# Will this change to a Trainium2 kernel pass its check?

The kernel runs 3 model parts in a row (ditxl, bertb, codegen350) on the 8 cores of one Trainium2 chip. It is written with Tile and Bass and kept as a source tree under src/, which a build step joins into one file. The check builds it, runs it in the instruction-level simulator with the race detector on, and compares the outputs with a reference. The source before the change passes.

## The change

~~~diff
--- a/src/bertb/ff.py
+++ b/src/bertb/ff.py
@@ -2,15 +2,15 @@
 from src.common.norm_t import Norm, affine, center, copies, mean_pe, scaled, variance
 from src.common.stream import RING
 from src.bertb import config as c
-UP, DOWN, STATS = (3, 0, 1), (4, 5), (6, 7)
+UP, DOWN, STATS = (0, 3, 1), (4, 5), (6, 7)
 PER = c.HC // 3
 def up(k):
     t, s, pe, act = k.t, k.s, k.pe, k.act
     pe.wait_ge(s.rows_u, 16)
     at = lambda q, i: k.bank(UP[q])[:, c.L * i : c.L * i + c.L]
     for q in range(3):
-        if q == 2:
-            pe.wait_ge(s.up_act, 9)
+        if q:
+            pe.wait_ge(s.up_act, 7 + q)
         for i in range(PER):
             m = PER * q + i
             pe.matmul(at(q, i), t.b_up[:], t.ident[: c.HC, m : m + 1].to_broadcast([c.HC, c.L]), start=i == 0, stop=False, skip_group_check=True)
--- a/src/bertb/out.py
+++ b/src/bertb/out.py
@@ -1,11 +1,10 @@
 from src.common import exchange
 from src.common.kernel import BF
 from src.bertb import config as c
-BANK = 2
-def rows(k):
+def rows(k, bank):
     t, s, pe, act = k.t, k.s, k.pe, k.act
     pe.wait_ge(s.bd_dve, 11)
-    ps = k.bank(BANK, dt=BF)[: c.L, : c.D]
+    ps = k.bank(bank, dt=BF)[: c.L, : c.D]
     for f in range(c.KC):
         last = pe.transpose(ps[:, 128 * f : 128 * f + 128], t.b_y[:, f, :], t.ident[:])
     last.then_inc(s.br_pe, 1)
--- a/src/codegen350/ff.py
+++ b/src/codegen350/ff.py
@@ -6,7 +6,7 @@
     t, s, pe = k.t, k.s, k.pe
     ps = k.bank(HID)[:, : 4 * c.B].rearrange("p (m b) -> p m b", m=4)
     if first == 0:
-        pe.wait_ge(s.late_f, 32)
+        pe.wait_ge(s.late_u, 16)
     for m in range(first, last_chunk):
         for j in range(c.KC):
             last = pe.matmul(ps[:, m, :], t.c_wup[:, j, 128 * m : 128 * m + 128], t.c_hT[:, j, :], start=j == 0, stop=j == c.KC - 1)
--- a/src/codegen350/load.py
+++ b/src/codegen350/load.py
@@ -9,14 +9,13 @@
     return tile[:], src.rearrange("b h (p two) e -> (h p) b (two e)", two=2)
 def keys(k, i):
     issue(k, c.KEYS[i], [piece(k, "k_past", i, (k.t.c_k0, k.t.c_k1, k.t.c_k2, k.t.c_k3)[i])])
-COUNTS = {"late_v": 96}
+COUNTS = {"late_f": 16, "late_v": 96}
 def qkv(k):
     for i, n in enumerate("qkv"):
         k.sp.dma_start(k.t.c_wqkv[:, i], k.ins["codegen350_w_" + n].rearrange("(k p) n -> p k n", p=128)).then_inc(k.s.late_q, 16)
-def ff(k):
-    for n in ("up", "down"):
-        dst = k.t.c_wup if n == "up" else k.t.c_wdn
-        k.sp.dma_start(dst[:], k.ins["codegen350_w_" + n].rearrange("(k p) n -> p k n", p=128)).then_inc(k.s.late_f, 16)
+def ff(k, i):
+    dst, name = ((k.t.c_wup, "w_up"), (k.t.c_wdn, "w_down"))[i]
+    k.sp.dma_start(dst[:], k.ins["codegen350_" + name].rearrange("(k p) n -> p k n", p=128)).then_inc((k.s.late_u, k.s.late_f)[i], 16)
 def values(k, i):
     k.sp.dma_start(*piece(k, "v_past", i, (k.t.c_v0, k.t.c_v1, k.t.c_v2, k.t.c_v3)[i])).then_inc(k.s.late_v, 16)
 def out(k):
--- a/src/common/sems.py
+++ b/src/common/sems.py
@@ -11,5 +11,5 @@
 CODEGEN350 = (
     "rows_c cr_pe cr_dve ck_pe ck_act ck_dve x_hand_c cl_pe cl_dve cl_act cq_pe cq_dve cq_act cs_pe cs_dve cs_act cf_pe cf_act cf_dve x_part x_out"
 ).split()
-NAMES = ["su_pool", "su_fix", "enda", "got0", "end", "got1", "end2", "late_q", "late_f", "late_v", "sent", "sent_h2", "sent_ff", "sent0", "own0", "sent1", "own1", "at_pe", "at_max", "at_row", "at_exp", "at_pv", "at_mix", *DITXL, *BERTB, *CODEGEN350, *STREAM]
+NAMES = ["su_pool", "su_fix", "enda", "got0", "end", "end2", "late_q", "late_u", "late_f", "late_v", "sent", "sent_h2", "sent_ff", "sent0", "own0", "sent1", "own1", "at_pe", "at_max", "at_row", "at_exp", "at_pv", "at_mix", *DITXL, *BERTB, *CODEGEN350, *STREAM]
 
--- a/src/plan.py
+++ b/src/plan.py
@@ -41,10 +41,10 @@
 assert received_end <= EARLY_AT + 2 * 6912 and k0_end <= MIDDLE_AT and weights_end <= k0_at and over_wo_end <= ff_at and k1_end <= ff_at + 10368
 assert c_acts_end <= k2_at and acts_end <= FIRST_AT, (c_acts_end - k2_at, acts_end - FIRST_AT)
 assert FREE >= 0, FREE
-LOADED = {"late_v": {"c_v0", "c_v1", "c_v2", "c_v3", "c_wo"}}
-LATE = LOADED["late_v"]
-NEW = {"c_nmax", "c_mrow", "c_ps", "c_dd", "c_u", "c_mix", "c_part", "b_out"}
+LOADED = {"late_f": {"c_wdn"}, "late_v": {"c_v0", "c_v1", "c_v2", "c_v3", "c_wo"}}
+LATE = LOADED["late_f"] | LOADED["late_v"]
+NEW = {"c_nmax", "c_mrow", "c_ps", "c_dd", "c_u", "c_mix", "c_part"}
 SUM = {"c_part", "c_pr", "c_blk", "c_y", "ident"}
 FIRST = {n for n, *_ in PLAN} - LATE - NEW - SUM | {"ident"}
-SECOND = NEW | LATE | {"c_sb", "c_nm", "c_p", "c_xm", "c_z", "c_v", "c_hid", "c_wdn", "c_hrow", "c_fr", "c_bdn", "ones", "ident", "b_y"}
+SECOND = NEW | LATE | {"c_sb", "c_nm", "c_p", "c_xm", "c_z", "c_v", "c_hid", "c_hrow", "c_fr", "c_bdn", "ones", "ident"}
 
--- a/src/schedule.py
+++ b/src/schedule.py
@@ -49,27 +49,29 @@
     down.down(k, 0, 6, 9)
     down.total(k, 0, 0), bqkv.hand_over(k, 0)
     down.total(k, 0, 1), bqkv.hand_over(k, 1)
-    for m in range(3):
+    for m in range(2):
         up.late(k, m, m + 1), up.gelu(k, 1, m, m + 1)
     k.act.preload_act_table_set("natural_log_exp_and_others")
 def bertb(k):
     bqkv.products(k), bqkv.empty(k)
     bheads.run(k, lambda: (down.total(k, 0, 2), boproj.residual(k)))
     boproj.send_mix(k, 8)
+    up.late(k, 2, 3)
+    k.pe.wait_ge(k.s.up_act, 6)
     up.late(k, 3, 1)
     k.pe.wait_ge(k.s.at_mix, 8)
     keys.turns(k, 0, (0, 4, 5))
     keys.turned(k, k.pe, 3)
     boproj.project(k)
+    k.pe.wait_ge(k.s.up_act, 7)
     up.late(k, 4, 2, 0, 4)
     boproj.ln_start(k)
     up.late(k, 4, 2, 4)
     boproj.ln_end(k)
-    k.pe.wait_ge(k.s.up_act, 8)
-    warm(k, 3, 3)
+    warm(k, 0, 6)
     rot.ranks(k), rot.masks(k)
     k.act.preload_act_table(ACT.Gelu_apprx_tanh)
-    up.gelu(k, 1, 3, 1), up.gelu(k, 1, 4, 2)
+    up.gelu(k, 1, 2, 3), up.gelu(k, 1, 3, 1), up.gelu(k, 1, 4, 2)
     ff.up(k), ff.residual(k)
     k.act.preload_act_table_set("natural_log_exp_and_others")
     keys.turns(k, 3, (6, 7))
@@ -90,16 +92,18 @@
     keys.turns(k, 8, (4,))
     k.pe.wait_ge(k.s.cr_dve, rot.COLUMNS)
     keys.turns(k, 9, (5,))
-    keys.turned(k, k.pe, 7)
-    keys.turns(k, 10, (6, 7))
-    keys.turned(k, k.pe, 12)
+    bout.rows(k, 3)
+    keys.turned(k, k.pe, 10)
     down.residual(k, 1)
 def codegen350(k):
     cqkv.ln_start(k)
     down.down(k, 1, 7, 9)
     cqkv.ln_end(k)
+    k.pe.wait_ge(k.s.dn_dve, 18)
+    k.pe.wait_ge(k.s.br_act, 1)
+    keys.turns(k, 10, (1, 2))
     k.pe.wait_ge(k.s.cr_dve, rot.ROT)
-    k.pe.wait_ge(k.s.dn_dve, 18)
+    keys.turned(k, k.pe, 12)
     cqkv.products(k)
     k.act.preload_act_table(ACT.Gelu_apprx_tanh)
     cff.up(k, 0, 2)
@@ -113,10 +117,8 @@
 def codegen350_end(k):
     scores.maximum(k)
     k.pe.wait_ge(k.s.ro_act, 4)
-    bout.rows(k)
     scores.exps(k)
     cff.share_start(k)
-    k.pe.wait_ge(k.s.br_act, 1)
     scores.values(k)
     cff.share(k)
 def program(k):
@@ -128,7 +130,7 @@
                 for out, src in pairs:
                     nc.sync.dma_start(out, src)
     used = lambda names: [v[:] for n, v in vars(t).items() if n in names]
-    first = {(s.enda, 1): used(FIRST) + [k.psum[:]], (s.got0, 1): [k.y0[:, :]]}
+    first = {(s.enda, 1): used(FIRST) + [k.psum[:]], (s.got0, 1): [k.y0[:, :], k.y1[:, :]]}
     for n, tensors in LOADED.items():
         first[getattr(s, n), COUNTS[n]] = used(tensors)
     with tc.tile_critical(name="layers", done=first):
@@ -141,13 +143,12 @@
         k.dve.wait_ge(s.ck_act, 6)
         k.dve.memset(t.c_nm[:], 0.0).then_inc(s.enda, 1)
         exchange.wait_rank0(k.sp, [s.x_y0_0, s.x_y0_1], 2, s.sent0, s.own0)
+        exchange.wait_rank0(k.sp, [s.x_y1_0], 1, s.sent1, s.own1)
         k.sp.nop().then_inc(s.got0, 1)
-    store((k.outs[0][:, :], k.y0[:, :]))
-    with tc.tile_critical(name="codegen350", done={(s.end, 1): used(SECOND) + [k.psum[:]], (s.got1, 1): [k.y1[:, :]]}):
+    store((k.outs[0][:, :], k.y0[:, :]), (k.outs[1][:, :], k.y1[:, :]))
+    with tc.tile_critical(name="codegen350", done={(s.end, 1): used(SECOND) + [k.psum[:]]}):
         codegen350_end(k)
         k.dve.memset(t.c_nm[:], 0.0).then_inc(s.end, 1)
-        exchange.wait_rank0(k.sp, [s.x_y1_0], 1, s.sent1, s.own1)
-        k.sp.nop().then_inc(s.got1, 1)
     with tc.tile_critical(name="sum", done={(s.end2, 1): used(SUM) + [k.psum[:]]}):
         cff.finish(k)
         k.sp.wait_ge(s.x_out, exchange.RECV)
@@ -155,5 +156,5 @@
         k.pool.wait_ge(s.sent, 10 * exchange.SENT)
         k.pool.wait_ge(s.sent_h2, 6 * exchange.SENT)
         k.pool.wait_ge(s.sent_ff, 6 * exchange.SENT)
-    store((k.outs[2].rearrange("t (r f) -> t r f", r=8), t.c_y[:]), (k.outs[1][:, :], k.y1[:, :]))
+    store((k.outs[2].rearrange("t (r f) -> t r f", r=8), t.c_y[:]))
 
--- a/src/stream_order.py
+++ b/src/stream_order.py
@@ -27,11 +27,12 @@
     g.qkv(k)
     wait(s.up_pe, 10)
     g.keys(k, 1)
+    wait(s.bu_pe, 3)
+    g.ff(k, 0)
     wait(s.x_hand_c, RECV)
-    g.ff(k)
     wait(s.bd_pe, 2)
     for i in range(4):
         g.values(k, i)
-    g.out(k)
+    g.ff(k, 1), g.out(k)
     wait(s.late_v, 96)
 
~~~

## Review

The diff changes the places of up.late, up.gelu, bout.rows, keys.turns and the waits on up_act inside src/schedule.py. In which order does the phase bertb issue its parts, and what stands between the moved calls?

~~~text
$ cat -n src/schedule.py | sed -n '1,80p'
1	from concourse import mybir
2	from src.bertb import ff, qkv as bqkv
3	from src.bertb import heads as bheads
4	from src.bertb import oproj as boproj
5	from src.bertb import out as bout
6	from src.codegen350 import ff as cff
7	from src.codegen350 import keys, rot, scores
8	from src.codegen350 import qkv as cqkv
9	from src import stream_order as stream
10	from src.codegen350.load import COUNTS
11	from src.plan import FIRST, LOADED, SECOND, SUM
12	from src.common import exchange, setup
13	from src.common.warm import warm
14	from src.ditxl import columns, down, heads, ln1, load, mod, oproj, out, own, qkv, up
15	BF, ACT = mybir.dt.bfloat16, mybir.ActivationFunctionType
16	def first_vectors(k):
17	    mod.silu(k)
18	    load.short_rows(k)
19	    columns.first_biases(k, 6)
20	    mod.first(k, 7)
21	    load.late_rows(k)
22	def start(k):
23	    k.act.preload_act_table_set("exp_and_others")
24	    setup.constants(k)
25	    load.early(k)
26	    qkv.fixed(k)
27	    mod.cond(k, 7)
28	    k.act.preload_act_table_set("natural_log_exp_and_others")
29	    ln1.ln1(k, lambda: first_vectors(k), lambda: mod.first_total(k, 7))
30	    mod.first_columns(k, 7)
31	    mod.apply_first(k)
32	def ditxl(k):
33	    heads.run(k)
34	    oproj.send_mix(k)
35	    mod.second_total(k, 4)
36	    own.own_rows(k, 4)
37	    bqkv.columns(k, 4)
38	    oproj.project(k, 0), oproj.ln2_start(k, 0), oproj.ln2_end(k, 0), oproj.send_h2(k, 0)
39	    oproj.project(k, 1)
40	    up.up(k, 0)
41	    oproj.ln2_start(k, 1)
42	    up.up(k, 1)
43	    oproj.ln2_end(k, 1), oproj.send_h2(k, 1)
44	    k.act.preload_act_table(ACT.Gelu_apprx_tanh)
45	    up.up(k, 2)
46	    bqkv.fixed(k)
47	    down.residual(k, 0)
48	    down.down(k, 0, 0, 6)
49	    down.down(k, 0, 6, 9)
50	    down.total(k, 0, 0), bqkv.hand_over(k, 0)
51	    down.total(k, 0, 1), bqkv.hand_over(k, 1)
52	    for m in range(3):
53	        up.late(k, m, m + 1), up.gelu(k, 1, m, m + 1)
54	    k.act.preload_act_table_set("natural_log_exp_and_others")
55	def bertb(k):
56	    bqkv.products(k), bqkv.empty(k)
57	    bheads.run(k, lambda: (down.total(k, 0, 2), boproj.residual(k)))
58	    boproj.send_mix(k, 8)
59	    up.late(k, 3, 1)
60	    k.pe.wait_ge(k.s.at_mix, 8)
61	    keys.turns(k, 0, (0, 4, 5))
62	    keys.turned(k, k.pe, 3)
63	    boproj.project(k)
64	    up.late(k, 4, 2, 0, 4)
65	    boproj.ln_start(k)
66	    up.late(k, 4, 2, 4)
67	    boproj.ln_end(k)
68	    k.pe.wait_ge(k.s.up_act, 8)
69	    warm(k, 3, 3)
70	    rot.ranks(k), rot.masks(k)
71	    k.act.preload_act_table(ACT.Gelu_apprx_tanh)
72	    up.gelu(k, 1, 3, 1), up.gelu(k, 1, 4, 2)
73	    ff.up(k), ff.residual(k)
74	    k.act.preload_act_table_set("natural_log_exp_and_others")
75	    keys.turns(k, 3, (6, 7))
76	    ff.down(k)
77	    keys.turned(k, k.pe, 5)
78	    ff.ln_start(k)
79	    down.down(k, 1, 0, 2)
80	    ff.ln_end(k)
~~~

The diff also moves calls in the later half of src/schedule.py and removes the semaphore got1. What do the sections after line 80 issue, and which waits stand ahead of the y0 and y1 stores?

~~~text
$ cat -n src/schedule.py | sed -n '81,160p'
81	    cqkv.hand_over(k)
82	    k.pool.wait_ge(k.s.x_hand_c, exchange.RECV)
83	    out.rows(k, 0)
84	    down.down(k, 1, 2, 7)
85	    rot.rotation(k, 5)
86	    k.pe.wait_ge(k.s.bd_act, 5)
87	    k.pe.wait_ge(k.s.ro_act, 1)
88	    keys.turns(k, 5, (6, 7, 0))
89	    k.pe.wait_ge(k.s.ro_act, 2)
90	    keys.turns(k, 8, (4,))
91	    k.pe.wait_ge(k.s.cr_dve, rot.COLUMNS)
92	    keys.turns(k, 9, (5,))
93	    keys.turned(k, k.pe, 7)
94	    keys.turns(k, 10, (6, 7))
95	    keys.turned(k, k.pe, 12)
96	    down.residual(k, 1)
97	def codegen350(k):
98	    cqkv.ln_start(k)
99	    down.down(k, 1, 7, 9)
100	    cqkv.ln_end(k)
101	    k.pe.wait_ge(k.s.cr_dve, rot.ROT)
102	    k.pe.wait_ge(k.s.dn_dve, 18)
103	    cqkv.products(k)
104	    k.act.preload_act_table(ACT.Gelu_apprx_tanh)
105	    cff.up(k, 0, 2)
106	    scores.scores(k)
107	    cff.up(k, 2, 4), cff.gelu(k)
108	    k.act.preload_act_table_set("natural_log_exp_and_others")
109	    k.pe.wait_ge(k.s.cq_dve, 4)
110	    for p in range(3):
111	        down.total(k, 1, p)
112	    out.rows(k, 1)
113	def codegen350_end(k):
114	    scores.maximum(k)
115	    k.pe.wait_ge(k.s.ro_act, 4)
116	    bout.rows(k)
117	    scores.exps(k)
118	    cff.share_start(k)
119	    k.pe.wait_ge(k.s.br_act, 1)
120	    scores.values(k)
121	    cff.share(k)
122	def program(k):
123	    tc, nc, s, t = k.tc, k.nc, k.s, k.t
124	    k.y0, k.y1 = nc.dram_tensor("y0_rows", [768, 1152], BF), nc.dram_tensor("y1_rows", [384, 768], BF)
125	    def store(*pairs):
126	        for arm in tc.SwitchCoreId([mybir.EngineType.SP], n=128):
127	            if arm.logical % 8 == 0:
128	                for out, src in pairs:
129	                    nc.sync.dma_start(out, src)
130	    used = lambda names: [v[:] for n, v in vars(t).items() if n in names]
131	    first = {(s.enda, 1): used(FIRST) + [k.psum[:]], (s.got0, 1): [k.y0[:, :]]}
132	    for n, tensors in LOADED.items():
133	        first[getattr(s, n), COUNTS[n]] = used(tensors)
134	    with tc.tile_critical(name="layers", done=first):
135	        stream.stream(k)
136	        start(k)
137	        ditxl(k)
138	        bertb(k)
139	        codegen350(k)
140	        k.dve.wait_ge(s.ro_act, 4)
141	        k.dve.wait_ge(s.ck_act, 6)
142	        k.dve.memset(t.c_nm[:], 0.0).then_inc(s.enda, 1)
143	        exchange.wait_rank0(k.sp, [s.x_y0_0, s.x_y0_1], 2, s.sent0, s.own0)
144	        k.sp.nop().then_inc(s.got0, 1)
145	    store((k.outs[0][:, :], k.y0[:, :]))
146	    with tc.tile_critical(name="codegen350", done={(s.end, 1): used(SECOND) + [k.psum[:]], (s.got1, 1): [k.y1[:, :]]}):
147	        codegen350_end(k)
148	        k.dve.memset(t.c_nm[:], 0.0).then_inc(s.end, 1)
149	        exchange.wait_rank0(k.sp, [s.x_y1_0], 1, s.sent1, s.own1)
150	        k.sp.nop().then_inc(s.got1, 1)
151	    with tc.tile_critical(name="sum", done={(s.end2, 1): used(SUM) + [k.psum[:]]}):
152	        cff.finish(k)
153	        k.sp.wait_ge(s.x_out, exchange.RECV)
154	        k.sp.nop().then_inc(s.end2, 1)
155	        k.pool.wait_ge(s.sent, 10 * exchange.SENT)
156	        k.pool.wait_ge(s.sent_h2, 6 * exchange.SENT)
157	        k.pool.wait_ge(s.sent_ff, 6 * exchange.SENT)
158	    store((k.outs[2].rearrange("t (r f) -> t r f", r=8), t.c_y[:]), (k.outs[1][:, :], k.y1[:, :]))
~~~

Lines 115-116 showed bout.rows after the wait for ro_act 4, from where the diff moves it into the bertb phase, and lines 59-73 showed up.late before ff.up. From the hunk up.late(k, 2, 3) in src/schedule.py: which banks does up.late fill, and what increments up_act?

~~~text
$ cat -n src/ditxl/up.py | sed -n '1,70p'
1	from src.common import exchange
2	from src.common.kernel import ACT
3	from src.common.stream import RING
4	from src.ditxl import config as c
5	BANKS = (1, 2, 3, 6, 7)
6	def up(k, p):
7	    t, s, pe = k.t, k.s, k.pe
8	    if p == 0:
9	        pe.wait_ge(k.ring[c.WUP % RING], 16 * (c.WUP // RING + 1))
10	    pe.wait_ge(getattr(s, f"x_h2_0{p}"), exchange.RECV)
11	    for m, n in enumerate(c.CHUNKS):
12	        for j in range(3 * p, 3 * p + 3):
13	            last = pe.matmul(k.bank(BANKS[m])[:n, :384], t.d_wup[:, j, 128 * m : 128 * m + n], t.d_h2a0[:, :, j, :], start=j == 0, stop=j == c.KC - 1)
14	        if p == c.PIECES - 1:
15	            last.then_inc(s.up_pe, 1)
16	    if p == c.PIECES - 1:
17	        for m in range(5):
18	            gelu(k, 0, m, BANKS[m])
19	def gelu(k, u, m, bank):
20	    t, s, act, n = k.t, k.s, k.act, c.CHUNKS[m]
21	    act.wait_ge(s.up_pe, 5 * u + m + 1)
22	    act.activation(t.d_hid[:n, m, :], k.bank(bank)[:n, :384], ACT.Gelu_apprx_tanh, bias=t.d_cols[:n, c.B_UP + m : c.B_UP + m + 1]).then_inc(s.up_act, 1)
23	def late(k, m, bank, first=0, last_chunk=c.KC):
24	    t, s, pe, n = k.t, k.s, k.pe, c.CHUNKS[m]
25	    if m == 0:
26	        for p in range(c.PIECES):
27	            pe.wait_ge(getattr(s, f"x_h2_1{p}"), exchange.RECV)
28	        k.act.wait_ge(s.dn_pe, 9)
29	    for j in range(first, last_chunk):
30	        last = pe.matmul(k.bank(bank)[:n, :384], t.d_wup[:, j, 128 * m : 128 * m + n], t.d_h2a1[:, :, j, :], start=j == 0, stop=j == c.KC - 1)
31	    if last_chunk == c.KC:
32	        last.then_inc(s.up_pe, 1)
~~~

Line 69 showed warm(k, 3, 3), which the diff turns into warm(k, 0, 6), and the diff renames banks. From k.bank in the ff.py hunk: where in src/ is a bank taken, and which constants name banks?

~~~text
$ grep -rnE 'k\.bank\(|^[A-Z_, ]*(BANK|UP|DOWN|STATS|HID|ACC|SUMS|TURN)[A-Z_, ]* = ' src
src/ditxl/down.py:5:BANKS = ((0, 4, 5), (1, 2, 3))
src/ditxl/down.py:6:SUM_BANKS = ((6, 7, 6), (1, 2, 1))
src/ditxl/down.py:19:        ps = k.bank(BANKS[u][m % 3])[:, :384]
src/ditxl/down.py:37:    ps = k.bank(SUM_BANKS[u][p])[:, : 3 * c.L]
src/ditxl/config.py:6:HID = 576
src/ditxl/config.py:13:B_MOD, B_O, B_DOWN, B_V, B_UP, B_Q, B_K, ROWS = 0, 36, 45, 54, 63, 68, 70, 72
src/ditxl/columns.py:7:    ps = k.bank(bank, dt=BF)[:, : c.M1]
src/ditxl/columns.py:15:    ps = k.bank(bank, dt=BF)[:, : c.ROWS]
src/ditxl/mod.py:10:    ps = k.bank(bank, dt=BF)[:, :2]
src/ditxl/mod.py:50:        last = pe.matmul(k.bank(bank)[:, :n], every[:, r, :], t.ident_f[:n, :n], start=r == 0, stop=r == 7)
src/ditxl/mod.py:53:    t, ps = k.t, k.bank(bank)
src/ditxl/mod.py:62:    ps = k.bank(bank)
src/ditxl/mod.py:80:    sums(k, k.bank(bank), k.t.d_wm2, range(c.M2), c.WM2)
src/ditxl/mod.py:82:    rest(k, k.bank(bank), k.t.d_wm2b, c.M2, c.WM2 + 1, k.t.d_m2, 4)
src/ditxl/mod.py:86:    rows(k, k.bank(bank), c.M2, t.d_m2, t.d_m2r, 4, 7)
src/ditxl/mod.py:94:    dve.tensor_add(t.d_mod[:].rearrange("p m f -> p (m f)"), k.bank(bank)[:, : c.M2], t.d_bm[:]).then_inc(s.md_dve, 1)
src/ditxl/own.py:9:    ps = k.bank(bank, dt=BF)[:, : c.KC * 2 * c.L].rearrange("p (f h l) -> p f h l", h=2, l=c.L)
src/ditxl/up.py:5:BANKS = (1, 2, 3, 6, 7)
src/ditxl/up.py:13:            last = pe.matmul(k.bank(BANKS[m])[:n, :384], t.d_wup[:, j, 128 * m : 128 * m + n], t.d_h2a0[:, :, j, :], start=j == 0, stop=j == c.KC - 1)
src/ditxl/up.py:22:    act.activation(t.d_hid[:n, m, :], k.bank(bank)[:n, :384], ACT.Gelu_apprx_tanh, bias=t.d_cols[:n, c.B_UP + m : c.B_UP + m + 1]).then_inc(s.up_act, 1)
src/ditxl/up.py:30:        last = pe.matmul(k.bank(bank)[:n, :384], t.d_wup[:, j, 128 * m : 128 * m + n], t.d_h2a1[:, :, j, :], start=j == 0, stop=j == c.KC - 1)
src/ditxl/qkv.py:4:TILE_BANK = (6, 7, 0, 1, 2, 3)
src/ditxl/qkv.py:5:V_BANK = (4, 5)
src/ditxl/qkv.py:6:TURN_BANK = ((6, 0), (2, 6))
src/ditxl/qkv.py:23:            last = pe.matmul(k.bank(TILE_BANK[n])[:, :288], t.d_hT[:, j, 128 * n : 128 * n + 128], t.d_wqkv[:, 0:2, j, :], start=j == 0, stop=j == c.KC - 1)
src/ditxl/qkv.py:29:        src = k.bank(TILE_BANK[n])[:, :288]
src/ditxl/qkv.py:35:    ps = k.bank(V_BANK[u])
src/ditxl/qkv.py:50:        ps = k.bank(TURN_BANK[h][i], 2)
src/ditxl/qkv.py:59:    ps, bias = k.bank(TURN_BANK[h][i], 2)[: c.E, : c.T], t.d_cols[: c.E, at : at + 1]
src/ditxl/out.py:4:BANKS = ((0, 4), (1, 2))
src/ditxl/out.py:9:        ps = k.bank(b, dt=BF)[: c.L, :]
src/ditxl/ln1.py:16:    slot, xh = k.bank(3 * (j % 2), 3), t.d_xh[:, j % 3, :]
src/ditxl/ln1.py:22:    slot = k.bank(3 * (j % 2), 3)[:, : 128 * c.KC].rearrange("p (f n) -> p f n", n=128)
src/ditxl/oproj.py:7:TURN = (0, 4)
src/ditxl/oproj.py:8:GROUP = ((1, 2, 3), (5, 0, 4))
src/ditxl/oproj.py:9:STATS = ((6, 7), (5, 0))
src/ditxl/oproj.py:18:    ps = k.bank(TURN[u], dt=BF)[:, : c.KC * c.L].rearrange("p (f l) -> p f l", l=c.L)
src/ditxl/oproj.py:32:        out = k.bank(GROUP[u][g])
src/common/warm.py:4:        k.pe.matmul(k.bank(bank), k.t.ident[:], rhs, start=True, stop=True)
src/common/norm_t.py:15:    ps = k.bank(m.banks[0])[:, : m.tokens]
(96 lines in all)
~~~

Lines 88-95 showed key turns addressed by bank numbers 4, 5, 6, 7 and 0, which the diff changes to 1 and 2 for the last pair. From keys.turns in that hunk: what does a turn wait for, and what does keys.turned wait on?

~~~text
$ cat -n src/codegen350/keys.py | sed -n '1,60p'
1	from src.common.kernel import BF
2	from src.common.stream import RING
3	from src.codegen350 import config as c
4	GROUPS = c.B // c.GROUP
5	def tile(k, b):
6	    t = k.t
7	    return (t.c_k0, t.c_k1, t.c_k2, t.c_k3)[b // c.PIECE], b % c.PIECE
8	def key_t(k, b):
9	    v, i = tile(k, b)
10	    return v[:, i, :]
11	ORDER = (6, 7, 8, 9, 10, 11, 0, 1, 2, 3, 4, 5)
12	def turn(k, r, bank):
13	    s, pe, engine = k.s, k.pe, (k.act, k.dve)[r % 2]
14	    first = c.GROUP * ORDER[r]
15	    v, i = tile(k, first)
16	    if i == 0:
17	        n = c.KEYS[first // c.PIECE]
18	        pe.wait_ge(k.ring[n % RING], 16 * (n // RING + 1))
19	    ps = k.bank(bank, dt=BF)
20	    for b in range(c.GROUP):
21	        last = pe.transpose(ps[:, 128 * b : 128 * b + 128], v[:, i + b, :], k.t.ident[:])
22	    last.then_inc(s.ck_pe, 1)
23	    engine.wait_ge(s.ck_pe, r + 1)
24	    out, src = v[:, i : i + c.GROUP, :], ps.rearrange("p (b n) -> p b n", n=128)
25	    if engine is k.act:
26	        engine.copy(out, src).then_inc(s.ck_act, 1)
27	    else:
28	        engine.tensor_copy(out, src).then_inc(s.ck_dve, 1)
29	def turns(k, first, banks):
30	    for i, bank in enumerate(banks):
31	        turn(k, first + i, bank)
32	def turned(k, engine, n):
33	    engine.wait_ge(k.s.ck_act, (n + 1) // 2)
34	    engine.wait_ge(k.s.ck_dve, n // 2)
~~~

up.late sets no bank guard of its own, gelu increments up_act in order (m is count 6 plus m for u=1), and turn waits for no earlier bank reader. Hazards from SUM_BANKS and BANKS in src/ditxl/down.py, printed by the grep, include the reuse of banks 0, 1, 2 and 3 and the br_act count. Which banks does down read, and which counts guard dn_dve 18?

~~~text
$ cat -n src/ditxl/down.py | sed -n '1,65p'
1	from src.common import exchange
2	from src.common.kernel import ALU
3	from src.common.stream import RING
4	from src.ditxl import config as c
5	BANKS = ((0, 4, 5), (1, 2, 3))
6	SUM_BANKS = ((6, 7, 6), (1, 2, 1))
7	def down(k, u, first, last_chunk):
8	    t, s, pe, dve = k.t, k.s, k.pe, k.dve
9	    if first == 0:
10	        if u == 0:
11	            for i in (c.WDN, c.WDN + 1):
12	                pe.wait_ge(k.ring[i % RING], 16 * (i // RING + 1))
13	            pe.wait_ge(s.op_act, 12)
14	        else:
15	            dve.wait_ge(s.sent_ff, 3 * exchange.SENT)
16	    for m in range(first, last_chunk):
17	        if m >= 3:
18	            pe.wait_ge(s.dn_dve, 9 * u + m - 2)
19	        ps = k.bank(BANKS[u][m % 3])[:, :384]
20	        for j, n in enumerate(c.CHUNKS):
21	            if m == 0:
22	                pe.wait_ge(s.up_act, 5 * u + j + 1)
23	            mm = pe.matmul(ps, t.d_wdn[:n, j, 128 * m : 128 * m + 128], t.d_hid[:n, j, :], start=j == 0, stop=j == 4)
24	        mm.then_inc(s.dn_pe, 1)
25	        dve.wait_ge(s.dn_pe, 9 * u + m + 1)
26	        dve.tensor_copy(t.d_part[:, :, m, :], ps.rearrange("p (s l) -> p s l", s=8)).then_inc(s.dn_dve, 1)
27	        if m % 3 == 2:
28	            p = m // 3
29	            k.pool.wait_ge(s.dn_dve, 9 * u + m + 1)
30	            f = slice(m - 2, m + 1)
31	            exchange.scatter(k, (t.d_pr0, t.d_pr1)[u][:, :, f, :], t.d_part[:, :, f, :], getattr(s, f"x_ff_{u}{p}"), "R p S m l -> S p R m l", s.sent_ff)
32	def residual(k, u):
33	    t, dve = k.t, k.dve
34	    dve.tensor_tensor(t.d_r[:, u], t.d_r[:, u], t.d_mbd[:].unsqueeze(2).to_broadcast([128, c.KC, c.L]), ALU.add).then_inc(k.s.rd_dve, 1)
35	def total(k, u, p):
36	    t, s, pe, dve = k.t, k.s, k.pe, k.dve
37	    ps = k.bank(SUM_BANKS[u][p])[:, : 3 * c.L]
38	    f = slice(3 * p, 3 * p + 3)
39	    pe.wait_ge(getattr(s, f"x_ff_{u}{p}"), exchange.RECV)
40	    if u == 0:
41	        pe.wait_ge(s.up_act, 5)
42	    else:
43	        pe.wait_ge(s.dn_dve, 18)
44	    if p == 2:
45	        pe.wait_ge(s.rd_dve, 10 * u + 4)
46	    for r in range(8):
47	        mm = pe.matmul(ps, t.ident[:], (t.d_pr0, t.d_pr1)[u][:, r, f, :], start=r == 0, stop=r == 7)
48	    mm.then_inc(s.rd_pe, 1)
49	    dve.wait_ge(s.rd_pe, 3 * u + p + 1)
50	    if p == 0:
51	        dve.wait_ge(s.rd_dve, 10 * u + 1)
52	    for m in range(3):
53	        j = 3 * p + m
54	        dve.scalar_tensor_tensor(t.d_y[:, u, j, :], ps[:, c.L * m : c.L * m + c.L], t.d_mod[:, 3, j : j + 1], t.d_r[:, u, j, :], ALU.mult, ALU.add).then_inc(s.rd_dve, 1)
~~~

The key turns showed that turn waits for no earlier reader of its bank, so bout.rows(k, 3) and turns 10 on banks 1 and 2 stand on explicit waits. From the hunk in src/bertb/out.py: who reads the bank, on which engine, and which semaphores are raised by sending the rows?

~~~text
$ cat -n src/bertb/out.py | sed -n '1,40p'
1	from src.common import exchange
2	from src.common.kernel import BF
3	from src.bertb import config as c
4	BANK = 2
5	def rows(k):
6	    t, s, pe, act = k.t, k.s, k.pe, k.act
7	    pe.wait_ge(s.bd_dve, 11)
8	    ps = k.bank(BANK, dt=BF)[: c.L, : c.D]
9	    for f in range(c.KC):
10	        last = pe.transpose(ps[:, 128 * f : 128 * f + 128], t.b_y[:, f, :], t.ident[:])
11	    last.then_inc(s.br_pe, 1)
12	    act.wait_ge(s.br_pe, 1)
13	    act.copy(t.b_out[:], ps).then_inc(s.br_act, 1)
14	    k.pool.wait_ge(s.br_act, 1)
15	    exchange.to_rank0(k, lambda r: k.y1[c.L * r : c.L * (r + 1), :], t.b_out[:], s.x_y1_0, s.sent1, s.own1)
~~~

The first grep was cut at 40 of 96 lines, so banks of src/bertb and src/codegen350 are not shown. From the banks moved in the diff: which banks does src/bertb take?

~~~text
$ grep -rnE 'k\.bank\(|^[A-Z_, ]*(BANK|UP|DOWN|STATS|HID|TURN|ROW|GROUP|OUT)[A-Z_, ]* = |banks=|Norm\(' src/bertb
src/bertb/ff.py:5:UP, DOWN, STATS = (3, 0, 1), (4, 5), (6, 7)
src/bertb/ff.py:10:    at = lambda q, i: k.bank(UP[q])[:, c.L * i : c.L * i + c.L]
src/bertb/ff.py:30:        act.activation(t.b_hid[:, PER * q : PER * q + PER, :], k.bank(UP[q])[:, : PER * c.L].rearrange("p (m l) -> p m l", l=c.L), ACT.Gelu_apprx_tanh).then_inc(s.bu_act, 1)
src/bertb/ff.py:43:            out = k.bank(DOWN[f // 3])[:, c.L * (f % 3) : c.L * (f % 3) + c.L]
src/bertb/ff.py:53:        out = k.bank(DOWN[g])[:, : 3 * c.L].rearrange("p (f l) -> p f l", l=c.L)
src/bertb/ff.py:57:    return Norm(t.b_r[:], t.b_rb[:], t.b_c[:], t.b_sq[:], t.b_rstd[:], t.b_t[:], t.eps5[:], c.D, STATS, (s.bd_pe, s.bd_dve, s.bd_act), {"pe": 2, "dve": 1, "act": 0})
src/bertb/config.py:9:B_V, B_O, G_A, B_A, B_DOWN, G_M, B_M, B_Q, B_K = 0, 6, 12, 18, 24, 30, 36, 42, 44
src/bertb/config.py:10:C_GA, C_BA, C_UP, C_DOWN, ROWS = 46, 54, 62, 66, 74
src/bertb/config.py:11:BROWS, WQKV, WO = 18, 20, 23
src/bertb/config.py:12:WUP, WDN = (25, 26, 27, 28), (30, 32, 33, 34)
src/bertb/plan.py:7:UP, DN = [128, KC, 768], [128, 6, D]
src/bertb/load.py:3:ROW_DMAS = 11
src/bertb/qkv.py:6:BANKS = (0, 4, 5)
src/bertb/qkv.py:13:    ps = k.bank(bank, dt=BF)[:, : c.ROWS]
src/bertb/qkv.py:40:            ps = k.bank(BANKS[i])[:, : c.T]
src/bertb/qkv.py:49:    ps = [k.bank(b)[:, : c.T] for b in BANKS]
src/bertb/qkv.py:65:    ps = k.bank(BANKS[2], dt=BF)[:, : c.T]
src/bertb/heads.py:6:O_BANKS = (6, 7)
src/bertb/out.py:4:BANK = 2
src/bertb/out.py:8:    ps = k.bank(BANK, dt=BF)[: c.L, : c.D]
src/bertb/oproj.py:6:TURN, GROUP, STATS = 0, (4, 5), (6, 7)
src/bertb/oproj.py:17:    ps = k.bank(TURN, dt=BF)[:, : c.KC * c.L].rearrange("p (f l) -> p f l", l=c.L)
src/bertb/oproj.py:27:        out = k.bank(GROUP[g])[:, : 3 * c.L]
src/bertb/oproj.py:38:    return Norm(t.b_r[:], t.b_rb[:], t.b_c[:], t.b_sq[:], t.b_rstd[:], t.b_t[:], t.eps5[:], c.D, STATS, (s.bo_pe, s.bo_dve, s.bo_act), {"pe": 3, "dve": 2, "act": 0})
~~~

The last reads showed down u=1 puts chunk m in BANKS[1][m % 3]: chunks 2, 5 and 8 use bank 3, and chunk 8 waits dn_dve 15; bout.rows reads its bank on Activation and raises br_act. From cqkv.ln_start in src/schedule.py, between bout.rows and down chunk 8: which waits does the tensor engine meet, and does one cover br_act 1?

~~~text
$ cat -n src/codegen350/qkv.py | sed -n '1,60p'
1	from src.common import exchange
2	from src.common.kernel import ALU
3	from src.common.norm_t import Norm, affine, center, mean_pe, scaled, variance
4	from src.codegen350 import config as c
5	BANKS = {"q": 0, "k": 4, "v": 5, "qr": 1, "kr": 2}
6	STATS = (6, 7)
7	def hand_over(k):
8	    k.pool.wait_ge(k.s.bd_dve, 11)
9	    exchange.gather(k, k.t.c_ya[:], k.t.b_y[:], k.s.x_hand_c, "R p k l -> S p R k l")
10	def ln(k):
11	    t, s = k.t, k.s
12	    base = {"pe": 0, "dve": 1, "act": -1}
13	    return Norm(t.c_x[:], t.c_x[:], t.c_c[:], t.c_sq[:], t.c_rstd[:], t.c_t[:], t.eps5[:], c.D, STATS, (s.cl_pe, s.cl_dve, s.cl_act), base, c.SUMS)
14	def ln_start(k):
15	    t, s, m = k.t, k.s, ln(k)
16	    k.dve.wait_ge(s.x_hand_c, exchange.RECV)
17	    for i in range(2):
18	        k.dve.tensor_copy(t.c_x[:, :, 48 * i : 48 * i + 48], t.c_ya[:, 6 + i, :, :]).then_inc(s.cl_dve, 1)
19	    k.pe.wait_ge(s.cl_dve, 2)
20	    mean_pe(k, m, 1), center(k, m, 1)
21	def ln_end(k):
22	    t, s, m = k.t, k.s, ln(k)
23	    variance(k, m, 1), scaled(k, m, 1)
24	    affine(k, m, 1, t.c_hT[:], t.b_cols[:, 46:54], t.b_cols[:, 54:62], [j % c.XC for j in range(c.KC)])
25	    k.dve.tensor_scalar(t.c_xm[:], t.c_x[:], t.c_first[:], None, ALU.mult).then_inc(s.cl_dve, 1)
26	def products(k):
27	    t, s, pe, dve, act = k.t, k.s, k.pe, k.dve, k.act
28	    for i, n in enumerate("qkv"):
29	        ps = k.bank(BANKS[n])[:, : c.B]
30	        if i == 0:
31	            pe.wait_ge(s.late_q, 48)
32	        for j in range(c.KC):
33	            if i == 0:
34	                pe.wait_ge(s.cl_dve, 5 + j)
35	            last = pe.matmul(ps, t.c_wqkv[:, i, j, :], t.c_hT[:, j, :], start=j == 0, stop=j == c.KC - 1)
36	        last.then_inc(s.cq_pe, 1)
37	    act.wait_ge(s.cq_pe, 3)
38	    for h in range(2):
39	        act.copy(t.c_v[:, h, :], k.bank(BANKS["v"])[64 * h : 64 * h + 64, : c.B]).then_inc(s.cq_act, 1)
40	    qr = k.bank(BANKS["qr"])[:, : 4 * c.B].rearrange("p (i b) -> p i b", i=4)
41	    kr = k.bank(BANKS["kr"])[:, : 2 * c.B].rearrange("p (h b) -> p h b", h=2)
42	    dve.wait_ge(s.cq_pe, 1)
43	    dve.tensor_copy(t.c_q[:], k.bank(BANKS["q"])[:, : c.B]).then_inc(s.cq_dve, 1)
44	    pe.wait_ge(s.cq_dve, 1)
45	    for i in range(4):
46	        last = pe.matmul(qr[:, i, :], t.c_rot4[:, i, :], t.c_q[:], start=True, stop=True)
47	    last.then_inc(s.cq_pe, 1)
48	    dve.wait_ge(s.cq_pe, 2)
49	    dve.tensor_copy(t.c_k[:], k.bank(BANKS["k"])[:, : c.B]).then_inc(s.cq_dve, 1)
50	    dve.wait_ge(s.cq_pe, 4)
51	    dve.tensor_copy(t.c_qbd[:], qr).then_inc(s.cq_dve, 1)
52	    pe.wait_ge(s.cq_dve, 2)
53	    for h in range(2):
54	        last = pe.matmul(kr[:, h, :], t.c_rot4[:, 2 * h, :], t.c_k[:], start=True, stop=True)
55	    last.then_inc(s.cq_pe, 1)
56	    dve.wait_ge(s.cq_pe, 5)
57	    dve.wait_ge(s.cq_dve, 3)
58	    own = t.c_qbd[:64].rearrange("p (h r) b -> p h r b", h=2)[:, :, 0, :]
59	    dve.tensor_mul(t.c_z[:], own, kr[:64]).then_inc(s.cq_dve, 1)
~~~

ln_start in src/codegen350/qkv.py calls the Norm helpers that src/bertb/ff.py also imports from src.common.norm_t, as the diff shows. For the bank 3 hazard: on which engines do center, mean_pe, copies and variance run, and which counts does the tensor engine wait for in them?

~~~text
$ cat -n src/common/norm_t.py | sed -n '1,70p'
1	from src.common.kernel import ACT, ALU
2	class Norm:
3	    def __init__(self, r, rb, c, sq, rstd, t, eps, width, banks, sems, base, sums=None):
4	        self.r, self.rb, self.c, self.sq, self.rstd, self.t, self.eps, self.width = r, rb, c, sq, rstd, t, eps, width
5	        self.banks, self.pe, self.dve, self.act, self.base = banks, *sems, base
6	        self.chunks, self.tokens = r.shape[1], r.shape[2]
7	        self.sums = list(range(self.chunks)) if sums is None else sums
8	def copies(k, m, groups):
9	    n = m.chunks // groups
10	    for g in range(groups):
11	        k.act.wait_ge(m.dve, m.base["dve"] + g + 1)
12	        k.act.copy(m.rb[:, n * g : n * g + n, :], m.r[:, n * g : n * g + n, :]).then_inc(m.act, 1)
13	def mean_pe(k, m, groups):
14	    n = m.chunks // groups
15	    ps = k.bank(m.banks[0])[:, : m.tokens]
16	    for i, j in enumerate(m.sums):
17	        if i < m.chunks and i % n == 0:
18	            k.pe.wait_ge(m.act, m.base["act"] + i // n + 1)
19	        last = k.pe.matmul(ps, k.t.ones[:], m.rb[:, j, :], start=i == 0, stop=i == len(m.sums) - 1)
20	    last.then_inc(m.pe, 1)
21	def center(k, m, groups):
22	    shape = [128, m.chunks, m.tokens]
23	    ps = k.bank(m.banks[0])[:, : m.tokens].unsqueeze(1).to_broadcast(shape)
24	    k.dve.wait_ge(m.pe, m.base["pe"] + 1)
25	    k.dve.wait_ge(m.dve, m.base["dve"] + groups)
26	    k.dve.scalar_tensor_tensor(m.c, ps, 1.0 / m.width, m.r, ALU.mult, ALU.subtract, reverse1=True).then_inc(m.dve, 1)
27	    k.act.wait_ge(m.dve, m.base["dve"] + groups + 1)
28	    k.act.activation(m.sq, m.c, ACT.Square, scale=float(m.width) ** -0.5).then_inc(m.act, 1)
29	def variance(k, m, groups):
30	    ps = k.bank(m.banks[1])[:, : m.tokens]
31	    k.pe.wait_ge(m.act, m.base["act"] + groups + 1)
32	    for i, j in enumerate(m.sums):
33	        last = k.pe.matmul(ps, k.t.ones[:], m.sq[:, j, :], start=i == 0, stop=i == len(m.sums) - 1)
34	    last.then_inc(m.pe, 1)
35	    k.act.wait_ge(m.pe, m.base["pe"] + 2)
36	    k.act.activation(m.rstd, ps, ACT.Ln, bias=m.eps).then_inc(m.act, 1)
37	    k.act.wait_ge(m.act, m.base["act"] + groups + 2)
38	    k.act.activation(m.rstd, m.rstd, ACT.Exp, scale=-0.5).then_inc(m.act, 1)
39	def scaled(k, m, groups):
40	    k.dve.wait_ge(m.act, m.base["act"] + groups + 3)
41	    k.dve.tensor_mul(m.t, m.c, m.rstd.unsqueeze(1).to_broadcast([128, m.chunks, m.tokens])).then_inc(m.dve, 1)
42	def affine(k, m, groups, out, gain, bias, of=None):
43	    k.dve.wait_ge(m.dve, m.base["dve"] + groups + 2)
44	    for j in range(out.shape[1]):
45	        i = j if of is None else of[j]
46	        k.dve.tensor_scalar(out[:, j, :], m.t[:, i, :], gain[:, j : j + 1], bias[:, j : j + 1], ALU.mult, ALU.add).then_inc(m.dve, 1)
~~~

The two files showed that ln_start makes the tensor engine wait for cl_dve 2 and cl_act 0 (base -1 plus 1); neither names br_act, and variance comes after down chunks 7 and 8. From rot.COLUMNS in the hunk context: do the rotation's vector steps order chunk 5's bank 3 copy before bout.rows, or br_act before chunk 8?

~~~text
$ cat -n src/codegen350/rot.py | sed -n '1,80p'
1	from src.common.kernel import ALU
2	from src.codegen350 import config as c
3	def ranks(k):
4	    t, s, dve = k.t, k.s, k.dve
5	    for arm in dve.switch_core_id(n=128):
6	        one = 1.0 if arm.logical % 8 == 0 else 0.0
7	        dve.memset(t.c_first[:], one).then_inc(s.cr_dve, 1)
8	        dve.memset(t.c_fr[:], one).then_inc(s.cr_dve, 1)
9	def masks(k):
10	    t, s, dve = k.t, k.s, k.dve
11	    for out, value in (
12	        (t.c_rot4[:], 0.0), (t.c_row[:, 0, :], 1.0), (t.c_row[:, 1, :], 0.0), (t.c_one[:], 1.0), (t.c_hrow[:, 0, 0:64], 1.0), (t.c_hrow[:, 1, 64:128], 1.0),
13	        (t.c_hrow[:, 0, 64:128], 0.0), (t.c_hrow[:, 1, 0:64], 0.0),
14	    ):
15	        dve.memset(out, value).then_inc(s.cr_dve, 1)
16	def rotation(k, bank):
17	    t, s, dve, pe = k.t, k.s, k.dve, k.pe
18	    dve.wait_ge(s.rows_c, 48)
19	    dve.wait_ge(s.cr_dve, 10)
20	    for h in range(2):
21	        for odd in range(2):
22	            at = slice(64 * h + odd, 64 * h + 32, 2)
23	            dve.tensor_copy(t.c_row[:, 0, at], t.c_cs[:, 0, :]).then_inc(s.cr_dve, 1)
24	            dve.tensor_scalar(t.c_row[:, 1, at], t.c_cs[:, 1, :], -1.0 if odd else 1.0, None, ALU.mult).then_inc(s.cr_dve, 1)
25	    pe.wait_ge(s.cr_dve, 18)
26	    ps = k.bank(bank)[:, 0:2]
27	    for i in range(2):
28	        last = pe.matmul(ps[:, i : i + 1], t.c_row[:, i, :], t.c_one[:], start=True, stop=True)
29	    last.then_inc(s.cr_pe, 1)
30	    pairs = t.ident[:].rearrange("p (a two) -> p a two", two=2)
31	    dve.wait_ge(s.cr_pe, 1)
32	    dve.tensor_copy(t.c_csc[:], ps).then_inc(s.cr_dve, 1)
33	    dve.tensor_copy(t.c_swap[:, :, 0], pairs[:, :, 1]).then_inc(s.cr_dve, 1)
34	    dve.tensor_copy(t.c_swap[:, :, 1], pairs[:, :, 0]).then_inc(s.cr_dve, 1)
35	    dve.wait_ge(s.cr_dve, 21)
36	    dve.tensor_scalar(t.c_swap[:], t.c_swap[:], t.c_csc[:, 1:2], None, ALU.mult).then_inc(s.cr_dve, 1)
37	    dve.wait_ge(s.cr_dve, 22)
38	    swapped = t.c_swap[:].rearrange("p a two -> p (a two)")
39	    dve.scalar_tensor_tensor(t.c_rot[:], t.ident[:], t.c_csc[:, 0:1], swapped, ALU.mult, ALU.add).then_inc(s.cr_dve, 1)
40	    dve.wait_ge(s.cr_dve, 23)
41	    for i in range(4):
42	        h, r = i // 2, i % 2
43	        dve.tensor_copy(t.c_rot4[:, i, 64 * r : 64 * r + 64], t.c_rot[:, 64 * h : 64 * h + 64]).then_inc(s.cr_dve, 1)
44	    dve.memset(t.c_p[:], 0.0).then_inc(s.cr_dve, 1)
45	COLUMNS, ROT = 19, 28
~~~

The norm lines also showed bank users 6 and 7 stay away from bank 3. From LOADED, NEW and SECOND in the src/plan.py hunk, where c_wdn loads late and b_out leaves NEW: what is the base of C_WEIGHTS, and are there offsets for b_out and c_wup?

~~~text
$ cat -n src/plan.py | sed -n '1,52p'
1	from concourse import mybir
2	from src.common.arena import BASE, END, run
3	from src.bertb import plan as b
4	from src.codegen350 import plan as c
5	from src.ditxl import plan as d
6	BF, F32 = mybir.dt.bfloat16, mybir.dt.float32
7	f, z = "load", "cout"
8	CONST, at = run(
9	    0,
10	    ("ident", [128, 128], BF, f, z), ("ones", [128, 128], BF, f, z), ("ident_f", [128, 128], F32, f, z), ("eps6", [128, 1], F32, f, z), ("eps5", [128, 1], F32, f, z),
11	)
12	D_COLS, at = d.columns(at)
13	B_COLS, at = b.columns(at)
14	C_CONSTS, EARLY_AT = c.consts(at)
15	EARLY, MIDDLE_AT = d.early(EARLY_AT)
16	D_FF, b_ff_at = d.ff(EARLY_AT)
17	B_FF, k0_at = b.ff(b_ff_at)
18	K0, k0_end = c.key(k0_at, 0, "oproj")
19	B_ROUND0, round0_end = b.over_round0(EARLY_AT)
20	C_RECEIVED, received_end = c.received(round0_end)
21	C_WO, _ = c.wo(EARLY_AT)
22	C_WEIGHTS, weights_end = c.weights(b_ff_at)
23	MIDDLE, ROWS_AT = d.middle(MIDDLE_AT)
24	ff_at = MIDDLE_AT + 20736
25	B_OVER_WO, over_wo_end = b.over_wo(MIDDLE_AT)
26	V012, _ = c.values(MIDDLE_AT, 0, 1, 2)
27	V3, _ = c.values(b_ff_at + 18432, 3)
28	C_VALUES = C_RECEIVED + V012 + V3 + C_WO
29	B_OVER_UP, k1_at = b.over_up(ff_at)
30	K1, k1_end = c.key(k1_at, 1, "bup")
31	ROWS, FIRST_AT = d.rows(ROWS_AT)
32	B_ACTS, acts_end = b.acts(ROWS_AT)
33	B_FIRST, k2_at = b.first(FIRST_AT)
34	C_WQKV, _ = c.wqkv(FIRST_AT)
35	C_ACTS, c_acts_end = c.acts(FIRST_AT + 13824)
36	K2, k3_at = c.key(k2_at, 2, "load")
37	K3, end = c.key(k3_at, 3, "load")
38	PLAN = CONST + D_COLS + B_COLS + C_CONSTS + EARLY + D_FF + B_FF + C_VALUES + C_WEIGHTS + MIDDLE + B_ROUND0 + B_OVER_WO + B_OVER_UP
39	PLAN += C_WQKV + ROWS + B_ACTS + B_FIRST + C_ACTS + K0 + K1 + K2 + K3
40	FREE = END - BASE - end
41	assert received_end <= EARLY_AT + 2 * 6912 and k0_end <= MIDDLE_AT and weights_end <= k0_at and over_wo_end <= ff_at and k1_end <= ff_at + 10368
42	assert c_acts_end <= k2_at and acts_end <= FIRST_AT, (c_acts_end - k2_at, acts_end - FIRST_AT)
43	assert FREE >= 0, FREE
44	LOADED = {"late_v": {"c_v0", "c_v1", "c_v2", "c_v3", "c_wo"}}
45	LATE = LOADED["late_v"]
46	NEW = {"c_nmax", "c_mrow", "c_ps", "c_dd", "c_u", "c_mix", "c_part", "b_out"}
47	SUM = {"c_part", "c_pr", "c_blk", "c_y", "ident"}
48	FIRST = {n for n, *_ in PLAN} - LATE - NEW - SUM | {"ident"}
49	SECOND = NEW | LATE | {"c_sb", "c_nm", "c_p", "c_xm", "c_z", "c_v", "c_hid", "c_wdn", "c_hrow", "c_fr", "c_bdn", "ones", "ident", "b_y"}
~~~

The rot lines answer half: COLUMNS 19 comes from a vector copy queued after down chunks 2 to 6, so chunk 5's bank 3 copy precedes bout.rows; no rot line orders br_act before chunk 8. The plan lines showed b_ff_at as base of C_WEIGHTS, but no offsets for b_out or c_wup, so these stay open. Does the check report a race on bank 3?

## Verdict

1. The change moves bout.rows to bank 3 before codegen350_end, reorders ff.up's banks, loads c_wup earlier, and places turns 10 and 11 on banks 1 and 2 after down chunks 7 and 8.
2. Before, bout.rows used bank 2 after the layers phase, and br_act 1 was awaited before scores.values.
3. Write side of bank 3: chunk 5 is read by the vector engine. bout.rows follows wait cr_dve 19 (src/schedule.py:91), raised at src/codegen350/rot.py:32, behind the copies of chunks 2 to 6. The write side of bank 3 is closed.
4. Read side: Activation copies bank 3 into b_out (src/bertb/out.py:13). Chunk 8 of down(k, 1, 7, 9) writes bank 3 (src/ditxl/down.py:5,19). Between them the tensor engine waits for ck_act 5 and ck_dve 5, cl_dve 2, cl_act 0, dn_dve 14 and 15. ck_act 5 is turn 8, queued before the row copy. The vector waits read there need no later Activation result; variance comes after chunk 8. The new br_act 1 wait stands after ln_end, too late. The read side of bank 3 should fire.
5. ff.up: bank 3 waits up_act 8 and bank 1 waits 9, matching gelu chunks 2 and 3. up.late(k, 3, 1) waits 6, up.late(k, 4, 2) waits 7. The banks of ff.up and up.late are closed. Turns on banks 1 and 2 wait dn_dve 18. Banks 1 and 2 are closed for these turns.
6. Open: bytes of b_out and of c_wup under the earlier load, and bank 0 under the earlier warm. The bank 3 overwrite weighs most: a race between Activation's read and the tensor engine's write.

Forecast: data race.

## The check

~~~text
tile_stack_ditxl_bertb_codegen350.py: 43 modules, 1829 lines
E   concourse.bass_interp.WorkerRaceCondition: Worker process crashed during simulation: 1 (exit code 1), 2 (exit code 1), 3 (exit code 1), 4 (exit code 1), 6 (exit code 1), 7 (exit code 1)
E   Worker 1 raised bass_rust.PsumBankConflict: PSUM bank conflict (core 0): PE WRITE(banks) and the earlier Activation READ(banks) both use PSUM bank 3, partitions 0-31, and nothing orders them: the earlier instruction is Activation instruction #96 and engine PE is only synchronized with Activation instructions through #95. Two engines may not access one 2048-byte PSUM bank within the same 32-partition quadrant at the same time, reads included and whether or not their bytes overlap (here partitions 0-47 on Activation and 0-127 on PE): the bank is one single-ported RAM per partition and the hardware does not arbitrate. On trn2 the NEFF runs to completion and NRT reports TRAINIUM_NC_ERROR_TYPE_PSUM_COLLISION (NRT_EXEC_COMPLETED_WITH_ERR, code 1004), a colliding read can return corrupted data and a colliding Activation or DVE write is mostly dropped; measured for every pairing of a PE write, an Activation read or write and a DVE read or write in one block, clean across quadrants and across banks. Order the two with a semaphore wait, or put them on different banks. (neuron-cc's schedule
E   Prior Instruction I-4455 : ACT TensorCopy wait:S[br_pe]>=1 out=[dt.bfloat16@timed_kernel/b_out_176_set:[[768, 48], [1, 768]]] in=[dt.bfloat16@banks_set+3072:[[8192, 48], [1, 768]]]  update:S[br_act]++1 layer=timed_kernel
E   Current Instruction I-4745 :  PE Matmult wait:S[dn_dve]>=15 out=[dt.float32@banks_set+1536:[[4096, 128], [1, 384]]] in=[dt.bfloat16@timed_kernel/d_hid_156_set:[[1920, 128], [1, 384]], dt.bfloat16@timed_kernel/d_wdn_172_set+1024:[[5760, 128], [1, 128]]] start_tensor_calc=True stop_tensor_calc=False tile_size=(128, 128) tile_position=(0, 0)  layer=timed_kernel
E   Prior READ AP: PhysicalAccessPattern(ap=[[8192, 48], [1, 768]], offset=3072, dtype=dt.bfloat16, dynamic_ap_info=None, memref='banks', memsetref='banks_set', shape_register=None, bass_ap=None)
E   Current WRITE AP: PhysicalAccessPattern(ap=[[4096, 128], [1, 384]], offset=1536, dtype=dt.float32, dynamic_ap_info=None, memref='banks', memsetref='banks_set', shape_register=None, bass_ap=None)
E   Prior Instruction Traceback:
E     File "test_sim_stack_ditxl_bertb_codegen350.py", line 1161, in test_tile_stack_ditxl_bertb_codegen350
E       _rtest()
E     File "test_sim_stack_ditxl_bertb_codegen350.py", line 867, in test_tile_stack_ditxl_bertb_codegen350
E       _ret = tile_stack_ditxl_bertb_codegen350_kernel(tc, ins, outs)
E     File "src/main.py:27, in tile_stack_ditxl_bertb_codegen350_kernel
E       schedule__program(k)
E     File "src/schedule.py:140, in schedule__program
E       schedule__bertb(k)
E     File "src/schedule.py:95, in schedule__bertb
E       bertb_out__rows(k, 3)
E     File "src/bertb/out.py:12, in bertb_out__rows
E       act.copy(t.b_out[:], ps).then_inc(s.br_act, 1)
E   Current Instruction Traceback:
E     File "test_sim_stack_ditxl_bertb_codegen350.py", line 1161, in test_tile_stack_ditxl_bertb_codegen350
E       _rtest()
E     File "test_sim_stack_ditxl_bertb_codegen350.py", line 867, in test_tile_stack_ditxl_bertb_codegen350
E       _ret = tile_stack_ditxl_bertb_codegen350_kernel(tc, ins, outs)
E     File "src/main.py:27, in tile_stack_ditxl_bertb_codegen350_kernel
E       schedule__program(k)
E     File "src/schedule.py:141, in schedule__program
E       schedule__codegen350(k)
E     File "src/schedule.py:100, in schedule__codegen350
E       ditxl_down__down(k, 1, 7, 9)
E     File "src/ditxl/down.py:23, in ditxl_down__down
E       mm = pe.matmul(ps, t.d_wdn[:n, j, 128 * m : 128 * m + 128], t.d_hid[:n, j, :], start=j == 0, stop=j == 4)
E   (The other workers' errors are in this exception's `raised`, and on stderr.)
1 failed
~~~

## Finding the cause

The check answered yes: it stopped on PSUM bank 3, between the row copy of b_out on Activation and the matmul of down chunk 8. The source orders and the message agree on both instructions. With the br_act wait moved ahead of down(k, 1, 7, 9), does the check pass, or does another hazard left open, b_out's or c_wup's bytes or bank 0, appear?

The message names a PE matmul write to PSUM bank 3 from src/schedule.py:100, down.down(k, 1, 7, 9), against the earlier Activation read at src/bertb/out.py:12, which copies the rows into b_out. PE is synchronized with Activation through instruction 95, and the row copy is instruction 96. The change calls bout.rows(k, 3) before down chunk 8. Chunk 8 takes BANKS[1][2], bank 3, and waits for dn_dve 15, which covers the vector copy of chunk 5 and says nothing of the row copy. keys.turned(k, k.pe, 10) waits for ck_act 5, the copy of turn 8, queued ahead of the row copy. The wait for br_act 1 that the change put after cqkv.ln_end comes behind chunk 8.

~~~diff
--- a/src/schedule.py
+++ b/src/schedule.py
@@ -97,10 +97,10 @@
     down.residual(k, 1)
 def codegen350(k):
     cqkv.ln_start(k)
+    k.pe.wait_ge(k.s.br_act, 1)
     down.down(k, 1, 7, 9)
     cqkv.ln_end(k)
     k.pe.wait_ge(k.s.dn_dve, 18)
-    k.pe.wait_ge(k.s.br_act, 1)
     keys.turns(k, 10, (1, 2))
     k.pe.wait_ge(k.s.cr_dve, rot.ROT)
     keys.turned(k, k.pe, 12)
~~~

The bank 3 conflict should be gone, since the tensor engine then waits for the row copy before chunks 7 and 8. The check likely passes; the bytes of b_out and c_wup were not worked out and remain the main doubt.

~~~text
tile_stack_ditxl_bertb_codegen350.py: 43 modules, 1829 lines
Relative error of output 0 in the simulator: 2.491e-03
Relative error of output 1 in the simulator: 5.698e-03
Relative error of output 2 in the simulator: 7.306e-03
1 passed
~~~

The fix was run again with one part left out at a time (lines of the changed kernel):
- src/schedule.py:100: needed; without it: E   concourse.bass_interp.WorkerRaceCondition: Worker process crashed during simulation: 1 (exit code 1), 2 (exit code 1), 4 (exit code 1), 5 (exit code 1), 7 (exit code 1), 8 (exit code 1)
- src/schedule.py:103: not needed, the check passes without it.

What is left of the fix, which passes:

~~~diff
--- a/src/schedule.py
+++ b/src/schedule.py
@@ -97,6 +97,7 @@
     down.residual(k, 1)
 def codegen350(k):
     cqkv.ln_start(k)
+    k.pe.wait_ge(k.s.br_act, 1)
     down.down(k, 1, 7, 9)
     cqkv.ln_end(k)
     k.pe.wait_ge(k.s.dn_dve, 18)
~~~

## Why

The change calls bout.rows(k, 3) before down.down(k, 1, 7, 9) in src/schedule.py. Activation copies PSUM bank 3 into b_out (src/bertb/out.py), and down chunk 8 writes the same bank, BANKS[1][2] in src/ditxl/down.py. Chunk 8 waits for dn_dve 15, which covers the vector copy of chunk 5, not the row copy; the wait for br_act 1 came after cqkv.ln_end. The check reported a PsumBankConflict between these two instructions. With a br_act 1 wait ahead of down.down(k, 1, 7, 9) it passed, with the later wait removed or kept; without either wait it raised WorkerRaceCondition. In these runs, a count of vector copies did not order the tensor engine's write behind an Activation read of the same bank, and a wait on that read's own semaphore ahead of the write did.

Read before the verdict: src/schedule.py:1-80, src/schedule.py:81-160, src/ditxl/up.py:1-70, src/codegen350/keys.py:1-60, src/ditxl/down.py:1-65, src/bertb/out.py:1-40, src/codegen350/qkv.py:1-60, src/common/norm_t.py:1-70, src/codegen350/rot.py:1-80, src/plan.py:1-52.
